# Will this change to a Trainium2 kernel pass its check?

The kernel runs 3 model parts in a row (sdxl, openelm, qwen317) on the 8 cores of one Trainium2 chip. It is written with Tile and Bass and kept as a source tree under src/, which a build step joins into one file. The check builds it, runs it in the instruction-level simulator with the race detector on, and compares the outputs with a reference. The source before the change passes.

## The change

~~~diff
--- a/src/schedule.py
+++ b/src/schedule.py
@@ -12,6 +12,9 @@
     for table in (s_plan.BANKS, e_plan.BANKS, q_plan.BANKS):
         k.t.plan_banks(table)
     return Stream(k, s_loads.loads(k) | e_loads.loads(k) | q_loads.loads(k))
+def probe(k, name):
+    with k.tc.collective(replica_groups=[list(range(8))], shared_outs=[k.t[name][:]], sems=0, stream="probe" + name) as cc:
+        cc.wait_entry_barrier(synchronizes=[])
 def run(k):
     stream = plan(k)
     with k.tc.manual_schedule():
@@ -22,8 +25,10 @@
             consts.make(s)
         qkv.run(k)
         qkv.exchange(k)
+        probe(k, "qT")
         setup.load(k)
         attn.run(k)
+        probe(k, "mixS")
         attn.exchange(k)
         stream.go("wco", "gate", "up", hold=["opR", "ckR", "cvR"])
         rows.run(k)
~~~

## Review

The change adds a function probe to src/schedule.py that opens a collective with an entry barrier, once after qkv.exchange and once after attn.run. Where in src/ are collectives, barriers, and shared_outs already used, and with which streams and semaphore counts?

~~~text
$ grep -rnE 'collective|entry_barrier|shared_outs|stream=|synchronizes|probe' src
src/common/outputs.py:10:    with k.tc.collective(replica_groups=ALL, shared_outs=[dst[:] for dst, _ in pairs], sems=len(pairs), stream=name) as cc:
src/common/outputs.py:16:                cc.wait_entry_barrier(synchronizes=[])
src/common/exchange.py:8:    cc.wait_inc(recv, inc, acquire=acquire, block_collective=block)
src/common/exchange.py:10:    with k.tc.collective(replica_groups=ALL, shared_outs=acquire, sems=1) as cc:
src/common/exchange.py:13:    with k.tc.collective(replica_groups=ALL, shared_outs=[ap for _, acquire in groups for ap in acquire], sems=len(groups)) as cc:
src/common/exchange.py:18:    with k.tc.collective(replica_groups=ALL, shared_outs=acquire, sems=1) as cc:
src/common/exchange.py:23:        with k.tc.collective(replica_groups=ALL, shared_outs=[dst for dst, _ in pairs], sems=len(pairs)) as cc:
src/common/exchange.py:26:                cc.wait_inc(recv, count, acquire=[dst], block_collective=True)
src/common/exchange.py:38:    with k.tc.collective(replica_groups=ALL, shared_outs=[dst[:] for dst, _ in pairs], sems=len(pairs), stream=name) as cc:
~~~

Collectives stand in src/common/exchange.py and src/common/outputs.py; the entry barrier with empty synchronizes was printed only in outputs.py line 16, with a stream name. How does exchange.py send and wait, and is any barrier involved there?

~~~text
$ cat -n src/common/exchange.py | sed -n '1,60p'
1	from contextlib import contextmanager
2	from src.common.peers import arms, route
3	ALL = [list(range(8))]
4	def issue(cc, recv, sends, acquire, block=False):
5	    inc = 0
6	    for dst, src, kind, pattern, sizes in sends:
7	        inc += cc.remote_dma_broadcast_einops(dst, src, remote_sem=recv, sizes=sizes or None, **{kind: pattern})
8	    cc.wait_inc(recv, inc, acquire=acquire, block_collective=block)
9	def send(k, sends, acquire, block=False):
10	    with k.tc.collective(replica_groups=ALL, shared_outs=acquire, sems=1) as cc:
11	        issue(cc, *cc.sems, sends, acquire, block)
12	def send_groups(k, groups):
13	    with k.tc.collective(replica_groups=ALL, shared_outs=[ap for _, acquire in groups for ap in acquire], sems=len(groups)) as cc:
14	        for recv, (sends, acquire) in zip(cc.sems, groups):
15	            issue(cc, recv, sends, acquire)
16	@contextmanager
17	def around(k, sends, acquire):
18	    with k.tc.collective(replica_groups=ALL, shared_outs=acquire, sems=1) as cc:
19	        yield
20	        issue(cc, *cc.sems, sends, acquire)
21	def all_gather(k, pairs, block=False, apart=False):
22	    if apart:
23	        with k.tc.collective(replica_groups=ALL, shared_outs=[dst for dst, _ in pairs], sems=len(pairs)) as cc:
24	            counts = [cc.remote_dma_broadcast_einops(dst, src, remote_sem=recv, repeat="R p f -> S p R f") for recv, (dst, src) in zip(cc.sems, pairs)]
25	            for recv, count, (dst, _) in zip(cc.sems, counts, pairs):
26	                cc.wait_inc(recv, count, acquire=[dst], block_collective=True)
27	        return
28	    send(k, [(dst, src, "repeat", "R p f -> S p R f", {}) for dst, src in pairs], [dst for dst, _ in pairs], block)
29	def sums_to_owners(dst, tiles, parts):
30	    rows = 16 * parts
31	    return [(dst[rows * m:rows * m + rows].rearrange_multi_partition("(c t) r f -> c t r f", c=parts), src[:], "rearrange",
32	             "R (S t) (c f) -> S c t R f", dict(c=parts)) for m, src in enumerate(tiles)]
33	def scatter_sums(k, dst, tiles, parts):
34	    send(k, sums_to_owners(dst, tiles, parts), [dst[:]])
35	def scatter_around(k, dst, tiles, parts):
36	    return around(k, sums_to_owners(dst, tiles, parts), [dst[:]])
37	def to_sibling(k, name, pairs):
38	    with k.tc.collective(replica_groups=ALL, shared_outs=[dst[:] for dst, _ in pairs], sems=len(pairs), stream=name) as cc:
39	        for rank, arm in arms(k):
40	            keywords, engines = route(arm, rank, rank ^ 1)
41	            for recv, (dst, src) in zip(cc.sems, pairs):
42	                cc.remote_dma(dst[:], src[:], remote_sem=recv, **keywords)
43	            for recv, (dst, _) in zip(cc.sems, pairs):
44	                cc.wait_inc(recv, engines, acquire=[dst[:]])
~~~

The first result listed the collectives of src/ but not how the library treats them. Where in lib/ are the entry barrier, the collective stream and its shared outputs defined?

~~~text
$ grep -rnE 'entry_barrier|def collective|shared_outs|synchronizes' lib/concourse
(library or docs, not printed)
~~~

src/common/exchange.py opens unnamed collectives in send, send_groups, around and all_gather, names a stream in to_sibling at line 38, and calls no barrier itself. The grep in lib/ pointed to the collective scope around lines 690 to 970 of lib/concourse/tile.py. What does that scope do on opening and closing, and what does it do with the stream?

~~~text
$ cat -n lib/concourse/tile.py | sed -n '686,765p'
(library or docs, not printed)
~~~

Lines 727 to 754 of lib/concourse/tile.py say that the marker of an announced arrival executes nothing by default, that with block_collective=True it is a Pool wait, and that a wait for a kept semaphore always executes; they did not show what opening a collective does. Where do the tiles qT and mixS and their accesses stand relative to the probes in src/schedule.py?

~~~text
$ cat -n src/schedule.py | sed -n '1,60p'
1	from src.common import consts, setup
2	from src.common.order import section
3	from src.common.stream import Stream
4	from src.openelm import attn as e_attn, ffn as e_ffn, hand_over, loads as e_loads, plan as e_plan, qkv as e_qkv, tables
5	from src.qwen317 import ffn as q_ffn, intake as q_intake, loads as q_loads, plan as q_plan
6	from src.sdxl import attn, ffn, loads as s_loads, plan as s_plan, qkv, rows
7	STEPS = ["setup", "s_self", "s_ckv", "s_mix", "s_oproj", "s_cq", "s_rows", "s_ag", "s_ffn", "s_rs", "e_in", "e_kv", "e_attn", "e_ag", "e_ffn", "e_rs",
8	         "q_in", "q_ag", "q_ffn", "q_rs", "q_sum", "end"]
9	def plan(k):
10	    for table in (consts.REGIONS, s_plan.REGIONS, e_plan.REGIONS, q_plan.REGIONS):
11	        k.t.place_all(table)
12	    for table in (s_plan.BANKS, e_plan.BANKS, q_plan.BANKS):
13	        k.t.plan_banks(table)
14	    return Stream(k, s_loads.loads(k) | e_loads.loads(k) | q_loads.loads(k))
15	def run(k):
16	    stream = plan(k)
17	    with k.tc.manual_schedule():
18	        stream.go("x", "qkv")
19	        stream.go("ckv", "wo", "wcq")
20	        setup.load_first(k)
21	        with section(k, "constants") as s:
22	            consts.make(s)
23	        qkv.run(k)
24	        qkv.exchange(k)
25	        setup.load(k)
26	        attn.run(k)
27	        attn.exchange(k)
28	        stream.go("wco", "gate", "up", hold=["opR", "ckR", "cvR"])
29	        rows.run(k)
30	        ffn.gather(k)
31	        setup.burst(k, "small_tables", k.pool, tables.small_loads(k))
32	        stream.go("down", "e_qkv", "e_wo", hold=["h3Ra", "h3Rb"])
33	        ffn.run(k)
34	        ffn.exchange(k)
35	        hand_over.finish(k)
36	        stream.go("e_up", hold=["rsR"])
37	        with e_qkv.exchange(k):
38	            hand_over.run(k)
39	        stream.go("q_gate0", "q_gate1", hold=["kvR"])
40	        e_attn.run(k)
41	        e_ffn.gather(k)
42	        stream.go("e_down", "q_up0", "q_up1", hold=["e_hRa", "e_hRb"])
43	        with e_ffn.exchange(k):
44	            e_ffn.run(k)
45	        stream.go("q_down0", hold=["e_rsR"])
46	        q_intake.run(k)
47	        q_ffn.gather(k)
48	        q_intake.own_out(k)
49	        q_intake.send_out(k)
50	        stream.go("q_down1", hold=["q_hR"])
51	        hand_over.store_out(k)
52	        q_intake.store_out(k)
53	        q_ffn.run(k)
54	        q_ffn.exchange(k)
55	        q_ffn.finish(k)
~~~

Which lines of src/ allocate, place, read or write qT and mixS?

~~~text
$ grep -rnE '\bqT\b|mixS' src
src/sdxl/attn.py:24:            inst = s.pe.eng.matmul(ps[:, 256 * half:256 * half + 256], t["qT"][rows, i, 128 * j:128 * j + 128], keys[rows, i, :], start=True, stop=True)
src/sdxl/attn.py:67:        self.mixes[i] = s.act.take(s.pe, self.mixed, order(t["mixS"][0:m, i, :], "m r t"), order(mp[0:m, :], "r m t"))
src/sdxl/attn.py:75:                inst = s.pe.eng.matmul(ps[:, 0:width], t["mixS"][0:rows, i, 128 * m:128 * m + 128], t["s_wo"][0:rows, i, a:a + width], start=i == 0, stop=i == 2)
src/sdxl/attn.py:112:        s.finished(s.pe, "qT", "kTo", "kTr", "vo", "vr", "P", "PT", "ident", "mixS", "s_wo", "memT", "s_wckv")
src/sdxl/attn.py:113:        s.finished(s.act, "P", "PT", "mixS", "st2")
src/sdxl/plan.py:45:    ("qT", 187392, [128, 3, 256], BF16, "s_self", "s_self"),
src/sdxl/plan.py:52:    ("mixS", 52480, [128, 3, 256], BF16, "s_self", "s_self"),
src/sdxl/qkv.py:36:            project("q", i, m, HALF, lambda kk: t["s_wq"][:, kk, cols], hT, (dve, act)[i % 2], t["qT"][0:m, i, :], SCALE)
src/sdxl/qkv.py:39:        s.finished(act, "qT", "hT", "st1", "vecs0", "epsc", "memT", *k.pair)
src/sdxl/qkv.py:40:        s.finished(dve, "qT", "hT", "st1", "vecs0", "x0", "x1", "xn0", "xn1", *k.pair)
~~~

The earlier lines of lib/concourse/tile.py named an entry, a ready signal and a token without their code. Where does lib/concourse define the opening of a collective, its ready signal, its streams and its exit?

~~~text
$ grep -rnE 'def (wait_entry_barrier|_entry_barrier_wait_once|collective|_collective|signal_|_open|remote_barrier|collective_barrier|collective_ready)|stream: |ready signal|without a send|no send' lib/concourse/tile_rust.pyi
(library or docs, not printed)
~~~

src/sdxl/plan.py lines 45 and 52 place qT at 187392 and mixS at 52480, both in the span s_self; attn.py lines 112 and 113 list them as finished. The grep of the stub tile_rust.pyi showed a stream argument at lines 119 and 141 and not the opening. Which lines of src/common define the tile table, its item lookup, finished and the section?

~~~text
$ grep -rnE 'def |class |release|no_sync|manual|priority|token' src/common
src/common/quarter.py:3:def pick(s, ps, y, lanes, pieces):
src/common/quarter.py:7:def rms_turn(s, ps, n, xn, st, small, bank, eps):
src/common/warm.py:1:def warm(s, n, stage):
src/common/outputs.py:3:def clear(s, *buffers):
src/common/outputs.py:7:def own(s, dst, src):
src/common/outputs.py:9:def to_rank_zero(k, name, pairs):
src/common/arena.py:5:class Arena:
src/common/arena.py:6:    def __init__(self, nc, steps):
src/common/arena.py:11:    def plan_banks(self, table):
src/common/arena.py:19:    def banks(self, stage, use):
src/common/arena.py:21:    def bank(self, stage, use, i=0):
src/common/arena.py:23:    def pair_of(self, stage, use, i=0):
src/common/arena.py:27:    def place(self, name, offset, shape, dtype, first, last):
src/common/arena.py:39:    def place_all(self, table):
src/common/arena.py:42:    def __getitem__(self, name):
src/common/banks.py:1:class Banks:
src/common/banks.py:2:    def __init__(self, s, stage):
src/common/banks.py:5:    def take(self):
src/common/banks.py:11:    def read(self, q, lane, n):
src/common/peers.py:4:def arms(k):
src/common/peers.py:7:def route(arm, rank, to):
src/common/stream.py:2:def tiles(w, p=128):
src/common/stream.py:4:def runs(w, groups, tiles):
src/common/stream.py:6:class Stream:
src/common/stream.py:7:    def __init__(self, k, loads):
src/common/stream.py:10:    def issue(self, done, steps):
src/common/stream.py:22:    def go(self, *steps, hold=()):
src/common/order.py:3:class Lane:
src/common/order.py:4:    def __init__(self, name, eng, sem):
src/common/order.py:7:    def start(self):
src/common/order.py:9:    def did(self, inst):
src/common/order.py:13:    def wait(self, lane, n=None):
src/common/order.py:18:    def copy(self, out, src, scale=None):
src/common/order.py:24:    def take(self, pe, n, out, src, scale=None):
src/common/order.py:27:class Section:
src/common/order.py:28:    def __init__(self, k, done):
src/common/order.py:33:    def ready(self, lane, n, *tensors):
src/common/order.py:35:    def finished(self, lane, *tensors):
src/common/order.py:37:    def close(self):
src/common/order.py:41:def section(k, name):
(75 lines in all)
~~~

The previous stub grep did not show where a collective is opened. Which lines of lib/concourse/tile.py define the opening of a collective, the handling of its stream and a zero count of semaphores?

~~~text
$ grep -rnE 'def (collective|_collective|wait_entry|_entry|_open|_check)|sems: |sems == |stream: |stream is|stream=|barrier_sem =|_COLLECTIVE|key=|not sems' lib/concourse/tile.py
(library or docs, not printed)
~~~

The grep of src/common printed the Arena class with its item lookup at arena.py line 42 and Section with finished at order.py line 35, without bodies. The grep of lib/concourse/tile.py pointed to the stream key at line 1854 and to a stream argument at line 2058. The hazards are a barrier semaphore that two streams share, a Pool wait for a peer that cannot answer, mixS bytes at 52480 reused before the second probe, and a refusal for sems=0. How does the opening choose its semaphore?

~~~text
$ cat -n lib/concourse/tile.py | sed -n '2105,2184p'
(library or docs, not printed)
~~~

Lines 2115 to 2135 of lib/concourse/tile.py show that ring slots are taken by count and that each taking is recorded; they did not show the opening or its signal. The grep had pointed to the token at line 1978 and to collective_fits at line 2027 of the same file. Is a collective with sems=0 allowed, and what limits or orders a named stream?

~~~text
$ cat -n lib/concourse/tile.py | sed -n '1978,2057p'
(library or docs, not printed)
~~~

Lines 2027 to 2052 of lib/concourse/tile.py, collective_fits, accept zero slots and ask whether the barrier semaphores are already allocated or can still be allocated; lines 1987 and 1988 make the name of the first barrier semaphore the token of an unnamed stream. The ids left for two new streams are not shown. What does attn.run do at its end with mixS, on which engines, and what does attn.exchange wait for?

~~~text
$ cat -n src/sdxl/attn.py | sed -n '62,135p'
62	            for hd in heads:
63	                p = 64 * (hd % 2)
64	                inst = s.pe.eng.matmul(mp[p:p + 64, :], v[:, 64 * hd:64 * hd + 64], t["PT"][:, (0, 1, 0, 1, 2)[hd], kt, :], start=kt == 0, stop=kt == 3)
65	        self.mixed = s.pe.did(inst)
66	        order = lambda ap, axes: ap.rearrange(f"p ({axes}) -> p r m t", r=8, m=2)
67	        self.mixes[i] = s.act.take(s.pe, self.mixed, order(t["mixS"][0:m, i, :], "m r t"), order(mp[0:m, :], "r m t"))
68	    def project(self, m, slots):
69	        s, t, used = self.s, self.s.k.t, {}
70	        for n, ps in enumerate(t.banks("attn", f"out{m}")):
71	            a, width = 512 * n, min(512, 1280 - 512 * n)
72	            for i in slots:
73	                s.pe.wait(s.act, self.mixes[i])
74	                rows = SLOTS[i]
75	                inst = s.pe.eng.matmul(ps[:, 0:width], t["mixS"][0:rows, i, 128 * m:128 * m + 128], t["s_wo"][0:rows, i, a:a + width], start=i == 0, stop=i == 2)
76	            if slots[-1] == 2:
77	                lane = (s.dve, s.act)[(n + m) % 2]
78	                used[lane.name] = lane, lane.take(s.pe, s.pe.did(inst), t[f"opS{m}"][:, a:a + width], ps[:, 0:width])
79	                s.ready(*used[lane.name], s.k.pair[t.uses["attn"][f"out{m}"][n] // 2])
80	        for lane, n in used.values():
81	            s.ready(lane, n, t[f"opS{m}"])
82	def run(k):
83	    with section(k, "attn") as s:
84	        make_pairs(s)
85	        heads, source = Heads(s), cross_kv.Products(s)
86	        heads.scores(0)
87	        heads.scores(1)
88	        warm(s, 8, "attn")
89	        heads.normalize(0)
90	        for u in range(2, 10):
91	            heads.scores(u)
92	            if u < 4:
93	                warm(s, 1 + u % 2, "attn")
94	            source.go((0, 0, 0, 0, 3, 3, 2, 3, 3, 2)[u])
95	            heads.normalize(u - 1)
96	            heads.turn(u - 2)
97	            if u == 6:
98	                heads.mix(0)
99	        heads.normalize(9)
100	        put = source.take()
101	        warm(s, 3, "attn")
102	        heads.turn(8)
103	        heads.mix(1)
104	        heads.turn(9)
105	        s.pe.wait(s.act, max(put, heads.exp[9]))
106	        heads.project(0, (0,))
107	        heads.mix(2)
108	        s.ready(s.act, heads.mixes[2], k.pair[2])
109	        heads.project(0, (1,))
110	        heads.project(0, (2,))
111	        heads.project(1, (0, 1, 2))
112	        s.finished(s.pe, "qT", "kTo", "kTr", "vo", "vr", "P", "PT", "ident", "mixS", "s_wo", "memT", "s_wckv")
113	        s.finished(s.act, "P", "PT", "mixS", "st2")
114	        s.finished(s.dve, "P", "PT", "st2")
115	def exchange(k):
116	    t = k.t
117	    send_groups(k, [(sums_to_owners(t["opR"], [t["opS0"], t["opS1"]], 2), [t["opR"][:]]), cross_kv.sends(k)])
~~~

attn.run multiplies from mixS on PE (line 75), writes it on ACT (line 67) and marks it finished at lines 112 and 113, and exchange at line 117 sends opS0 and opS1; what exchange waits for was not shown beyond the announced arrivals in exchange.py line 8. Does the changed kernel build and run clean?

## Verdict

1. The change opens two collectives over all 8 cores, with zero slots, streams probeqT and probemixS, and an entry barrier wait with empty synchronizes. Their bodies send no data and write no tile.
2. Bytes: plan.py places qT at 187392 and mixS at 52480, both for s_self. The last uses of both tiles in attn.run are marked finished at attn.py lines 112 and 113, before the second probe. Whether another live tile covers these bytes was not read, but a probe stores no data there, so this risk is light.
3. Slots: collective_fits in tile.py line 2042 accepts zero. No increment reaches a ring slot through the probes.
4. Barrier counts: The two stream names are different, and each is opened once, so likely each count belongs to one barrier. The allocation itself was not read; open.
5. Deadlock: both probes stand outside rank arms in schedule.py's run, so each core reaches them in the same order. The opening, the signal and the wait's queue position were not read; open, weighed as unlikely.
6. Weightiest risk: collective_fits, at tile.py lines 2043 to 2051, asks for barrier semaphores that are already allocated or can still be allocated, and two new streams likely need more. The remaining ids were not read; open. to_sibling and to_rank_zero already use named streams, which closes nothing. Weighed together, the kernel likely passes, slower at best.

Forecast: passes.

## The check

~~~text
tile_stack_sdxl_openelm_qwen317.py: 41 modules, 1611 lines
Relative error of output 0 in the simulator: 4.892e-03
Relative error of output 1 in the simulator: 6.229e-03
Relative error of output 2 in the simulator: 7.330e-03
1 passed
~~~

## What the pass rests on

The changed kernel built and passed, with errors of 4.892e-03, 6.229e-03 and 7.330e-03. The open points are where the entry wait stands and which semaphores the two streams take. The earlier grep put wait_entry_barrier at line 1200 of lib/concourse/tile.py; what does it issue, and what does it require?

~~~text
$ cat -n lib/concourse/tile.py | sed -n '1200,1235p'
(library or docs, not printed)
~~~

The same open point on semaphores led to the stream key at line 1854 of lib/concourse/tile.py, found by the earlier grep. How does the stream name enter the choice of barrier semaphores?

~~~text
$ cat -n lib/concourse/tile.py | sed -n '1854,1932p'
(library or docs, not printed)
~~~

The earlier greps left the bodies of Section and of finished in src/common/order.py unread. What do finished and the closing of a section declare for Tile?

~~~text
$ cat -n src/common/order.py | sed -n '1,60p'
1	from contextlib import contextmanager
2	from concourse import mybir
3	class Lane:
4	    def __init__(self, name, eng, sem):
5	        self.name, self.eng, self.sem = name, eng, sem
6	        self.start()
7	    def start(self):
8	        self.n, self.seen = 0, {}
9	    def did(self, inst):
10	        inst.then_inc(self.sem, 1)
11	        self.n += 1
12	        return self.n
13	    def wait(self, lane, n=None):
14	        n = lane.n if n is None else n
15	        if self.seen.get(lane.name, 0) < n:
16	            self.eng.wait_ge(lane.sem, n)
17	            self.seen[lane.name] = n
18	    def copy(self, out, src, scale=None):
19	        if self.name == "act":
20	            return self.did(self.eng.copy(out, src) if scale is None else self.eng.activation(out, src, mybir.ActivationFunctionType.Copy, scale=scale))
21	        if scale is None:
22	            return self.did(self.eng.tensor_copy(out, src))
23	        return self.did(self.eng.tensor_scalar(out=out, in0=src, scalar1=scale, scalar2=None, op0=mybir.AluOpType.mult))
24	    def take(self, pe, n, out, src, scale=None):
25	        self.wait(pe, n)
26	        return self.copy(out, src, scale)
27	class Section:
28	    def __init__(self, k, done):
29	        self.k, self.done, self.last = k, done, []
30	        self.pe, self.act, self.dve, self.pool = (k.lanes[n] for n in ("pe", "act", "dve", "pool"))
31	        for lane in k.lanes.values():
32	            lane.start()
33	    def ready(self, lane, n, *tensors):
34	        self.done.setdefault((lane.sem, n), []).extend(t[:] for t in tensors)
35	    def finished(self, lane, *tensors):
36	        self.last.append((lane, [self.k.t[t] if isinstance(t, str) else t for t in tensors]))
37	    def close(self):
38	        for lane, tensors in self.last:
39	            self.ready(lane, lane.n, *tensors)
40	@contextmanager
41	def section(k, name):
42	    done = {}
43	    with k.tc.tile_critical(name=name, done=done):
44	        s = Section(k, done)
45	        yield s
46	        s.close()
~~~

Lines 1200 to 1209 of tile.py issue the wait through Pool and are meant for a core that does not begin the basic block with a transfer, since a transfer brings the wait along; lines 1854 to 1863 make the barrier key from the replica groups and the stream, with one barrier set per key, or two with alternate_barrier_sems. order.py lines 33 to 46 hand the finished tiles to tile_critical. Which code in lib/concourse refuses a barrier signal that nothing waits for, and with what message?

~~~text
$ grep -rnE '(never|not|without|no) (a )?(wait|awaited|waited|waits|consumed)[^"]*(barrier|signal)|(barrier|signal)[^"]*(never|not|without|no) (a )?(wait|awaited|waited|waits|consumed)' lib/concourse
(library or docs, not printed)
~~~

The grep showed an assertion text about a body that never waited for its entry barrier at line 2565 of lib/concourse/tile.py. Under which condition does it fire?

~~~text
$ cat -n lib/concourse/tile.py | sed -n '2500,2575p'
(library or docs, not printed)
~~~

_collective_dealloc at lines 2564 to 2566 of lib/concourse/tile.py asserts that barrier_waited is filled, and line 2517 adds each ready signal's increments to the expected count of the barrier semaphore. Does the check still pass when the entry wait is taken out of probe?

The probe's only body line in src/schedule.py, wait_entry_barrier, waits on the Pool queue for the stream's entry barrier. The body of a probe sends nothing, so no transfer carries that wait in its place. Without the line, barrier_waited likely stays empty, and the assertion at line 2564 of _collective_dealloc should refuse the kernel while it is built, at the closing of the first probe, for qT.

~~~diff
--- a/src/schedule.py
+++ b/src/schedule.py
@@ -14,7 +14,7 @@
     return Stream(k, s_loads.loads(k) | e_loads.loads(k) | q_loads.loads(k))
 def probe(k, name):
     with k.tc.collective(replica_groups=[list(range(8))], shared_outs=[k.t[name][:]], sems=0, stream="probe" + name) as cc:
-        cc.wait_entry_barrier(synchronizes=[])
+        pass
 def run(k):
     stream = plan(k)
     with k.tc.manual_schedule():
~~~

The build should stop with the assertion "tc.collective body never waited for its entry barrier" when the qT probe closes, and the 8 cores should not run.

~~~text
tile_stack_sdxl_openelm_qwen317.py: 41 modules, 1611 lines
src/main.py:13: in tile_stack_sdxl_openelm_qwen317_kernel
src/schedule.py:28: in schedule__run
src/schedule.py:16: in schedule__probe
E   AssertionError: tc.collective body never waited for its entry barrier
1 failed
~~~

## Why

Each probe in src/schedule.py opens a collective over 8 cores with no slots; its body is one wait_entry_barrier and no send. With that line the kernel built and passed. With pass in its place the build stopped at the first probe, for qT. The refusal is the assertion in _collective_dealloc, lib/concourse/tile.py lines 2564 to 2566, which fails when barrier_waited is empty as the collective closes. So the run bears out that this wait is what gets these bodies past that assertion. It does not isolate why the rest is safe: stream names, number and places of the probes were not varied, and the refused version never reached the cores. In these runs the kernel held without probes and with probes that wait for their entry barrier, and failed when the first probe's body neither sent nor waited.

Read before the verdict: src/common/exchange.py:1-60, lib/concourse/tile.py:686-765, src/schedule.py:1-60, lib/concourse/tile.py:2105-2184, lib/concourse/tile.py:1978-2057, src/sdxl/attn.py:62-135.
